# Will this change to a Trainium2 kernel pass its check?

The kernel runs 3 model parts in a row (internlm, longf, tinymoe) on the 8 cores of one Trainium2 chip. It is written with Tile and Bass and kept as a source tree under src/, which a build step joins into one file. The check builds it, runs it in the instruction-level simulator with the race detector on, and compares the outputs with a reference. The source before the change passes.

## The change

~~~diff
--- a/src/common/exchange.py
+++ b/src/common/exchange.py
@@ -3,6 +3,9 @@
 def send(g, to, out, in_, recv, sent):
     pid, rid, mask = to
     g.remote_dma(out, in_, recv, sent, pid, rid, mask)
+PROBE = {}
+def probe(g, arm):
+    signal(g, arm, 0, PROBE[rank(arm)], PROBE["sent"])
 def port(partition):
     return partition % 32 // 4 * 2 + partition // 64
 def dealt(moves, engines, turn, rows):
@@ -16,6 +19,7 @@
         first = turn * max(1, len({p for p, _ in mine}) // 4) % len(mine)
         yield [piece for _, piece in mine[first:] + mine[:first]]
 def send_all(g, arm, moves, recv, sent, own=ALL, rows=4):
+    probe(g, arm)
     transfers = []
     for close in (True, False):
         peers = [p for p in moves if near(arm, p) == close]
--- a/src/main.py
+++ b/src/main.py
@@ -1,7 +1,7 @@
 from contextlib import nullcontext
 from types import SimpleNamespace
 from src import schedule
-from src.common import arena, consts, stream
+from src.common import arena, consts, exchange, stream
 from src.common.types import BF
 from src.internlm import plan as internlm
 from src.longf import plan as longf
@@ -36,6 +36,8 @@
     sems = {n: tc.alloc_semaphore(n, fresh=True) for n in internlm.REMOTE + longf.REMOTE + tinymoe.REMOTE}
     sems |= {n: tc.alloc_semaphore(n) for n in internlm.LOCAL + longf.LOCAL + tinymoe.LOCAL + internlm.SENT + longf.SENT + tinymoe.SENT}
     sems |= {n: tc.alloc_semaphore(n) for n in schedule.SEMAPHORES}
+    exchange.PROBE.update({r: tc.alloc_semaphore(f"probe{r}", fresh=True) for r in range(8)})
+    exchange.PROBE["sent"] = tc.alloc_semaphore("probesent")
     k.s = SimpleNamespace(**sems)
     for name, programs, begun, outputs in schedule.SECTIONS:
         section(k, name, programs, begun and getattr(k.s, begun), {n: getattr(k.s, sem) for n, sem in outputs.items()})
--- a/src/tinymoe/reduce.py
+++ b/src/tinymoe/reduce.py
@@ -1,3 +1,4 @@
+from src.common import exchange
 from src.common.exchange import send_all
 from src.common.routes import CORES, EIGHT, IDS, NEAR, rank
 from src.tinymoe.config import GROUPS, ROWS_OUT, SLICE, SUM_IN, SUM_OUT, TOKENS
@@ -10,6 +11,9 @@
     g, t, s = k.nc.gpsimd, k.t, k.s
     for n in range(GROUPS):
         for arm in g.switch_core_id(n=IDS):
+            if n == 0:
+                g.wait_ge(s.hs, 3)
+                exchange.probe(g, arm)
             g.wait_ge(s.pa if n % 2 else s.pd, n // 2 + 1)
             me, moves = rank(arm), {}
             for odd in (me % 2, 1 - me % 2):
@@ -30,6 +34,8 @@
 def finish_pool(k):
     g, t, s = k.nc.gpsimd, k.t, k.s
     for arm in g.switch_core_id(n=IDS):
+        g.wait_ge(s.x6r, SUM_IN)
+        exchange.probe(g, arm)
         g.wait_ge(s.su, 1)
         me = rank(arm)
         whole, half = SLICE * me + 64 * (me % 2), SLICE * me + 128 * (1 - me % 2)
@@ -43,4 +49,8 @@
     g.nop().then_inc(s.y2d, 1)
     g.wait_ge(s.x6s, SUM_OUT)
     g.wait_ge(s.x7s, EIGHT)
+    for arm in g.switch_core_id(n=IDS):
+        g.wait_ge(exchange.PROBE["sent"], 19 if rank(arm) < 3 else 18)
+        for r in range(8 if rank(arm) == 0 else 0):
+            g.wait_ge(exchange.PROBE[r], 19 if r < 3 else 18)
 
~~~

## Review

The change adds a probe signal at every send_all, at two places in src/tinymoe/reduce.py, and a final count of 18 or 19. This look asks what signal and send_all do in src/common/exchange.py and which arguments signal passes on.

~~~text
$ cat -n src/common/exchange.py | sed -n '1,60p'
1	from concourse.bass_core_rust import Dst, RemoteDMATransfer
2	from src.common.routes import ALL, for_signal, near, rank, route, shares
3	def send(g, to, out, in_, recv, sent):
4	    pid, rid, mask = to
5	    g.remote_dma(out, in_, recv, sent, pid, rid, mask)
6	def port(partition):
7	    return partition % 32 // 4 * 2 + partition // 64
8	def dealt(moves, engines, turn, rows):
9	    visits = {}
10	    for out, in_, base in moves:
11	        for lo in range(0, out.shape[0], rows):
12	            visits.setdefault(port(base + lo), []).append((out[lo : lo + rows], in_[lo : lo + rows]))
13	    pieces = [(p, visits[p][n]) for n in range(max(map(len, visits.values()))) for p in sorted(visits) if n < len(visits[p])]
14	    for e in range(engines):
15	        mine = pieces[e::engines]
16	        first = turn * max(1, len({p for p, _ in mine}) // 4) % len(mine)
17	        yield [piece for _, piece in mine[first:] + mine[:first]]
18	def send_all(g, arm, moves, recv, sent, own=ALL, rows=4):
19	    transfers = []
20	    for close in (True, False):
21	        peers = [p for p in moves if near(arm, p) == close]
22	        for peer, engines in zip(peers, shares(own if close else route(arm, peers[0])[2], len(peers)) if peers else ()):
23	            pid, rid, _ = route(arm, peer)
24	            for engine, pieces in zip(engines, dealt(moves[peer], len(engines), rank(arm), rows)):
25	                pieces = [([in_], [Dst(out, rid=rid, pnc=pid, write_sem=recv)]) for out, in_ in pieces]
26	                transfers.append(RemoteDMATransfer(dma_engine_mask=1 << engine, pieces=pieces))
27	    g.remote_dma_fused(transfers, local_sem=sent)
28	def signal(g, arm, peer, recv, sent):
29	    pid, rid, mask = for_signal(arm, peer)
30	    g.remote_sem_update(recv, sent, pid, rid, mask)
~~~

Lines 28 to 30 of src/common/exchange.py show signal taking its route from for_signal. This look asks which waits, sends and increments stand in src/tinymoe/reduce.py around the places where the change inserts its new waits.

~~~text
$ cat -n src/tinymoe/reduce.py | sed -n '1,60p'
1	from src.common.exchange import send_all
2	from src.common.routes import CORES, EIGHT, IDS, NEAR, rank
3	from src.tinymoe.config import GROUPS, ROWS_OUT, SLICE, SUM_IN, SUM_OUT, TOKENS
4	from src.tinymoe.down import group
5	def copy(k, g, engine):
6	    engine.wait_ge(k.s.yy, g + 1)
7	    dve = engine is k.nc.vector
8	    (engine.tensor_copy if dve else engine.copy)(k.t.part[:, 3 * g : 3 * g + 3].rearrange("p b t -> p (b t)"), group(k, g)).then_inc(k.s.pd if dve else k.s.pa, 1)
9	def scatter_pool(k):
10	    g, t, s = k.nc.gpsimd, k.t, k.s
11	    for n in range(GROUPS):
12	        for arm in g.switch_core_id(n=IDS):
13	            g.wait_ge(s.pa if n % 2 else s.pd, n // 2 + 1)
14	            me, moves = rank(arm), {}
15	            for odd in (me % 2, 1 - me % 2):
16	                whole, lo = 3 * n + 2 * odd, 64 * odd
17	                moves[2 * n + odd] = [(t.got[:, me], t.part[:, whole], 0), (t.goth[:, me], t.part[lo : lo + 64, 3 * n + 1], 0)]
18	            send_all(g, arm, moves, s.x6r, s.x6s)
19	def sum_pe(k):
20	    pe, t, y = k.nc.tensor, k.t, k.bank[5][0:TOKENS, 0:SLICE]
21	    pe.wait_ge(k.s.sl, 4)
22	    pe.wait_ge(k.s.x6r, SUM_IN)
23	    for r in range(CORES):
24	        pe.matmul(y[:, 0:128], t.got[:, r], t.ident, start=r == 0, stop=r == CORES - 1, skip_group_check=True)
25	        last = pe.matmul(y[:, 128:SLICE], t.goth[:, r], t.ident[0:64, 0:64], start=False, stop=r == CORES - 1, skip_group_check=True)
26	    last.then_inc(k.s.sm, 1)
27	def sum_dve(k):
28	    k.nc.vector.wait_ge(k.s.sm, 1)
29	    k.nc.vector.tensor_copy(k.t.tb, k.bank[5][0:TOKENS, 0:SLICE]).then_inc(k.s.su, 1)
30	def finish_pool(k):
31	    g, t, s = k.nc.gpsimd, k.t, k.s
32	    for arm in g.switch_core_id(n=IDS):
33	        g.wait_ge(s.su, 1)
34	        me = rank(arm)
35	        whole, half = SLICE * me + 64 * (me % 2), SLICE * me + 128 * (1 - me % 2)
36	        send_all(g, arm, {0: [(t.y2[:, whole : whole + 128], t.tb[:, 0:128], 0), (t.y2[:, half : half + 64], t.tb[:, 128:SLICE], 0)]}, s.x7r, s.x7s, NEAR)
37	    for arm in g.switch_core_id(n=IDS):
38	        if rank(arm) < 3:
39	            g.wait_ge(s.x5s, ROWS_OUT)
40	        if rank(arm) == 0:
41	            g.wait_ge(s.x7r, EIGHT * CORES)
42	    g.clobber_nop([g.lower_ap(t.y2)])
43	    g.nop().then_inc(s.y2d, 1)
44	    g.wait_ge(s.x6s, SUM_OUT)
45	    g.wait_ge(s.x7s, EIGHT)
~~~

The diff puts one probe at the head of send_all, which stands at lines 18 to 27 of src/common/exchange.py before the change, so send_all gains one probe for each time it is invoked. This look asks where in src/ send_all, signal and switch_core_id appear, so that the probes of each core can be counted.

~~~text
$ grep -rnE 'send_all\(|signal\(|switch_core_id' src
src/tinymoe/reduce.py:12:        for arm in g.switch_core_id(n=IDS):
src/tinymoe/reduce.py:18:            send_all(g, arm, moves, s.x6r, s.x6s)
src/tinymoe/reduce.py:32:    for arm in g.switch_core_id(n=IDS):
src/tinymoe/reduce.py:36:        send_all(g, arm, {0: [(t.y2[:, whole : whole + 128], t.tb[:, 0:128], 0), (t.y2[:, half : half + 64], t.tb[:, 128:SLICE], 0)]}, s.x7r, s.x7s, NEAR)
src/tinymoe/reduce.py:37:    for arm in g.switch_core_id(n=IDS):
src/tinymoe/enter.py:8:    for arm in engine.switch_core_id(n=IDS):
src/tinymoe/enter.py:40:    for arm in k.nc.sync.switch_core_id(n=IDS):
src/tinymoe/enter.py:45:    for arm in g.switch_core_id(n=IDS):
src/tinymoe/enter.py:48:            send_all(g, arm, {peer: [(t.hx[:, rank(arm)], t.hown, 0)] for peer in order(rank(arm))}, s.x5r, s.x5s, NEAR)
src/internlm/plan.py:41:    for arm in k.nc.sync.switch_core_id(n=IDS):
src/internlm/plan.py:51:    for arm in k.nc.sync.switch_core_id(n=IDS):
src/internlm/deliver.py:22:    for arm in g.switch_core_id(n=IDS):
src/internlm/deliver.py:34:    for arm in sp.switch_core_id(n=IDS):
src/internlm/gather.py:6:    for arm in g.switch_core_id(n=IDS):
src/internlm/gather.py:16:            send_all(g, arm, moves, s.x1r1, s.x1s)
src/internlm/gather.py:18:            send_all(g, arm, moves, s.x1r0, s.x1s, NEAR, 16)
src/common/routes.py:23:def for_signal(arm, peer):
src/common/consts.py:31:    for arm in g.switch_core_id(n=IDS):
src/common/exchange.py:18:def send_all(g, arm, moves, recv, sent, own=ALL, rows=4):
src/common/exchange.py:28:def signal(g, arm, peer, recv, sent):
src/common/exchange.py:29:    pid, rid, mask = for_signal(arm, peer)
src/longf/parts.py:14:    for arm in g.switch_core_id(n=IDS):
src/longf/parts.py:20:        send_all(g, arm, moves, s.x4b, s.x4bs)
src/longf/handover.py:7:    for arm in g.switch_core_id(n=IDS):
src/longf/handover.py:11:        send_all(g, arm, {peer: [(t.lx[:, l, me % 2], t.yT[:, 0:3], 0)] for peer in order(me)[::2]}, getattr(s, f"x2r{l}"), s.x2s, NEAR)
src/longf/handover.py:14:    for arm in g.switch_core_id(n=IDS):
src/longf/handover.py:19:        send_all(g, arm, {me ^ 4: inner}, s.x2h, s.x2hs)
src/longf/mlp.py:19:    for arm in g.switch_core_id(n=IDS):
src/longf/mlp.py:23:        send_all(g, arm, {peer: [own] for peer in order(me)[::2]}, s.x4r, s.x4s)
src/longf/finish.py:10:    for arm in g.switch_core_id(n=IDS):
src/longf/finish.py:12:            signal(g, arm, peer, s.y1c, s.y1cs)
src/longf/finish.py:26:    for arm in g.switch_core_id(n=IDS):
src/longf/finish.py:35:    for arm in sp.switch_core_id(n=IDS):
src/longf/scatter.py:6:    for arm in g.switch_core_id(n=IDS):
src/longf/scatter.py:12:        send_all(g, arm, moves, s.x3r, s.x3s)
~~~

The grep listed ten send_all sites and one existing signal site in src/longf/finish.py line 12. This look asks how that existing signal is waited for and counted, and which engine issues it.

~~~text
$ cat -n src/longf/finish.py | sed -n '1,60p'
1	from src.common import layernorm
2	from src.common.exchange import send, signal
3	from src.common.routes import CORES, EIGHT, IDS, order, rank, to_any
4	from src.longf.config import HALO, MIX_OUT, PART_OUT, X1_OUT
5	from src.tinymoe.config import SUM_OUT
6	def ready_pool(k):
7	    g, s = k.nc.gpsimd, k.s
8	    g.wait_ge(s.x4s, X1_OUT)
9	    g.wait_ge(s.x4bs, PART_OUT)
10	    for arm in g.switch_core_id(n=IDS):
11	        for peer in order(0) if rank(arm) == 0 else ():
12	            signal(g, arm, peer, s.y1c, s.y1cs)
13	def pe(k):
14	    layernorm.pair_pe(k, 1)
15	def dve(k):
16	    dve, t, s = k.nc.vector, k.t, k.s
17	    dve.wait_ge(s.zz, 3)
18	    layernorm.stats_dve(k, 1, t.x1)
19	    layernorm.spread_dve(k, 1)
20	    layernorm.centre_dve(k, t.x1, t.vec[:, 2])
21	    layernorm.scale_dve(k, 1, 2, t.y1b, t.vec[:, 3]).then_inc(s.yb, 1)
22	def act(k):
23	    layernorm.deviation_act(k, 1)
24	def pool(k):
25	    g = k.nc.gpsimd
26	    for arm in g.switch_core_id(n=IDS):
27	        g.wait_ge(k.s.yb, 1)
28	        g.wait_ge(k.s.y1c, 1)
29	        send(g, to_any(arm, 0), k.t.y1[:, rank(arm)], k.t.y1b, k.s.y1r, k.s.y1s)
30	def arrived_sp(k):
31	    sp, s = k.nc.sync, k.s
32	    sp.wait_ge(s.x2hs, HALO)
33	    sp.wait_ge(s.x3s, MIX_OUT)
34	    sp.wait_ge(s.y1s, EIGHT)
35	    for arm in sp.switch_core_id(n=IDS):
36	        if rank(arm) == 0:
37	            sp.wait_ge(s.y1cs, CORES)
38	            sp.wait_ge(s.y1r, EIGHT * CORES)
39	            sp.wait_ge(s.x6s, SUM_OUT)
40	    sp.clobber_nop([sp.lower_ap(k.t.y1)])
41	    sp.nop().then_inc(s.y1d, 1)
~~~

Lines 12, 28 and 37 of src/longf/finish.py show the signals from core 0 matched by a wait for 1 on each core and a wait for CORES on the sent count, so each signal likely counts 1. Hazards to close: the total of 18 or 19 against the probes each core issues; a block at the new waits for hs 3 and x6r; an unordered wait on the probe semaphores. This look asks in what order the sections of src/schedule.py stand.

~~~text
$ cat -n src/schedule.py | sed -n '1,80p'
1	from src.order import attention, experts, longf, mlp
2	SECTIONS = (
3	    ("attention", attention.PROGRAMS, "go1", {}),
4	    ("longf", longf.PROGRAMS, "go2", {}),
5	    ("mlp", mlp.PROGRAMS, "go3", {}),
6	    ("experts", experts.PROGRAMS, "go4", {"y2": "y2d"}),
7	    ("arrival", experts.ARRIVAL, None, {"y0": "y0d", "y1": "y1d"}),
8	)
9	SEMAPHORES = ("go1", "go2", "go3", "go4", "y0d", "y1d", "y2d")
~~~

Lines 2 to 8 of src/schedule.py list five sections in order, with experts carrying y2 and arrival carrying y0 and y1. This look asks which programs each section places on which engine, to find how often the gpsimd programs with send_all run.

~~~text
$ grep -rnE . src/order
src/order/experts.py:1:from src.common import warm
src/order/experts.py:2:from src.internlm import deliver
src/order/experts.py:3:from src.longf import finish
src/order/experts.py:4:from src.tinymoe import down, enter, experts, plan, reduce
src/order/experts.py:5:def sp(k):
src/order/experts.py:6:    plan.load_pieces(k, 8, 15)
src/order/experts.py:7:def pe(k):
src/order/experts.py:8:    enter.spread_pe(k)
src/order/experts.py:9:    warm.pe(k, 5, 2)
src/order/experts.py:10:    for e in range(5):
src/order/experts.py:11:        experts.pe(k, "gate", e)
src/order/experts.py:12:        experts.pe(k, "up", e)
src/order/experts.py:13:        if e:
src/order/experts.py:14:            down.pe(k, e - 1)
src/order/experts.py:15:    down.pe(k, 4)
src/order/experts.py:16:    warm.pe(k, 8, 3)
src/order/experts.py:17:    reduce.sum_pe(k)
src/order/experts.py:18:def act(k):
src/order/experts.py:19:    k.nc.scalar.preload_act_table_set("silu_and_others")
src/order/experts.py:20:    for e in range(5):
src/order/experts.py:21:        experts.silu_act(k, e)
src/order/experts.py:22:    for g in (1, 3):
src/order/experts.py:23:        reduce.copy(k, g, k.nc.scalar)
src/order/experts.py:24:def dve(k):
src/order/experts.py:25:    enter.gain_dve(k)
src/order/experts.py:26:    for e in range(5):
src/order/experts.py:27:        experts.hidden_dve(k, e)
src/order/experts.py:28:    for g in (0, 2):
src/order/experts.py:29:        reduce.copy(k, g, k.nc.vector)
src/order/experts.py:30:    reduce.sum_dve(k)
src/order/experts.py:31:def pool(k):
src/order/experts.py:32:    finish.ready_pool(k)
src/order/experts.py:33:    finish.pool(k)
src/order/experts.py:34:    reduce.scatter_pool(k)
src/order/experts.py:35:    reduce.finish_pool(k)
src/order/experts.py:36:PROGRAMS = (sp, pool, pe, act, dve)
src/order/experts.py:37:ARRIVAL = (deliver.arrived_sp, finish.arrived_sp)
src/order/longf.py:1:from src.common import warm
src/order/longf.py:2:from src.internlm import output as first
src/order/longf.py:3:from src.longf import attend, handover, plan, project, scatter
(319 lines in all)
~~~

Lines 31 to 35 of src/order/experts.py place ready_pool, finish.pool, scatter_pool and finish_pool in that order on the pool program, and the listing was cut at the start of src/order/longf.py. This look asks which pool programs src/order/longf.py runs and in what order.

~~~text
$ cat -n src/order/longf.py | sed -n '1,60p'
1	from src.common import warm
2	from src.internlm import output as first
3	from src.longf import attend, handover, plan, project, scatter
4	from src.tinymoe import plan as mplan
5	def sp(k):
6	    handover.out_sp(k)
7	    mplan.load_pieces(k, 1, 3)
8	    plan.load_small(k)
9	    mplan.load_small(k)
10	    plan.load_output(k)
11	    mplan.load_pieces(k, 3, 4)
12	    plan.load_up(k)
13	def pe(k):
14	    first.begin_pe(k, 1)
15	    for b in (3, 4, 5):
16	        first.block_pe(k, 1, b)
17	    warm.pe(k, 14, 6)
18	    for n in range(2):
19	        project.pe(k, n)
20	    for u in (10, 11, 12):
21	        attend.scores_pe(k, u)
22	    first.begin_pe(k, 2)
23	    attend.turn_pe(k, 10)
24	    first.block_pe(k, 2, 6, 0, 8)
25	    attend.turn_pe(k, 11)
26	    attend.mix_pe(k, 10)
27	    first.block_pe(k, 2, 6, 8, 16)
28	    attend.turn_pe(k, 12)
29	    attend.mix_pe(k, 11)
30	    first.block_pe(k, 2, 7, 0, 8)
31	    attend.mix_pe(k, 12)
32	    first.block_pe(k, 2, 7, 8, 16)
33	    for u in (13, 14, 15):
34	        attend.scores_pe(k, u)
35	    attend.turn_pe(k, 13)
36	    for u in (14, 15):
37	        attend.turn_pe(k, u)
38	        attend.mix_pe(k, u - 1)
39	    attend.mix_pe(k, 15)
40	def act(k):
41	    for n in range(2):
42	        project.act(k, n)
43	    for step, u in zip("xxtxttxxtxtt", (10, 11, 10, 12, 11, 12, 13, 14, 13, 15, 14, 15)):
44	        (attend.exp_act if step == "x" else attend.turned_act)(k, u)
45	def dve(k):
46	    first.dve(k, 1)
47	    for n in range(2):
48	        project.dve(k, n)
49	    steps = {"m": attend.max_dve, "w": attend.weigh_dve, "o": attend.mixed_dve}
50	    for step, u in zip("mmwmwowoommwmwowoo", (10, 11, 10, 12, 11, 10, 12, 11, 12, 13, 14, 13, 15, 14, 13, 15, 14, 15)):
51	        steps[step](k, u)
52	def pool(k):
53	    handover.sent_pool(k)
54	    handover.halo_pool(k)
55	    scatter.pool(k)
56	PROGRAMS = (sp, pool, pe, act, dve)
~~~

Lines 52 to 55 of src/order/longf.py place sent_pool, halo_pool and scatter.pool on pool. This look asks what the mlp pool program runs.

~~~text
$ cat -n src/order/mlp.py | sed -n '60,100p'
60	    parts.add_dve(k)
61	    finish.dve(k)
62	    for _ in enter.owners(k.nc.vector):
63	        enter.scale_dve(k)
64	        enter.picked_dve(k)
65	def pool(k):
66	    mlp.share_pool(k)
67	    parts.pool(k, 0)
68	    parts.pool(k, 1)
69	    deliver.pool(k, range(3, 8))
70	    enter.pool(k)
71	    deliver.pool(k, range(3))
72	PROGRAMS = (sp, pool, pe, act, dve)
~~~

The grep placed one send_all in src/tinymoe/enter.py line 48, beneath a condition that was not shown. This look asks which cores reach it, since the change expects 19 for ranks below 3, and who increments hs.

~~~text
$ cat -n src/tinymoe/enter.py | sed -n '1,70p'
1	from src.common import root
2	from src.common.consts import REP
3	from src.common.exchange import send_all
4	from src.common.routes import IDS, NEAR, order, rank
5	from src.common.types import ACT, ALU
6	from src.tinymoe.config import CHUNKS, HALF, ROWS, ROWS_IN, ROWS_OUT, SOURCES
7	def owners(engine):
8	    for arm in engine.switch_core_id(n=IDS):
9	        if rank(arm) < SOURCES:
10	            yield arm
11	def squares_act(k):
12	    k.nc.scalar.wait_ge(k.s.yb, 1)
13	    k.nc.scalar.activation(k.t.xn, k.t.y1b, ACT.Square, accum_out=k.t.ln[:, 4:5]).then_inc(k.s.rq, 1)
14	def pair_pe(k):
15	    k.nc.tensor.wait_ge(k.s.rq, 1)
16	    k.nc.tensor.wait_ge(k.s.yb, 1)
17	    k.nc.tensor.matmul(k.bank[4][:, 388:389], k.t.pair, k.t.ln[:, 4:5], start=True, stop=True).then_inc(k.s.rq, 1)
18	def rms_act(k):
19	    t, rq = k.t, k.s.rq
20	    k.nc.scalar.wait_ge(rq, 2)
21	    root.act(k, rq, 2, k.bank[4][:, 388:389], t.ln[:, 5:6], t.ln[:, 6:7], 1.0 / HALF, t.eps6)
22	def scale_dve(k):
23	    k.nc.vector.wait_ge(k.s.rq, 4)
24	    k.nc.vector.tensor_scalar(k.t.xn, k.t.y1b, k.t.ln[:, 6:7], None, ALU.mult).then_inc(k.s.xs, 1)
25	def pick_pe(k):
26	    pe, t = k.nc.tensor, k.t
27	    pe.wait_ge(k.s.dd, 1)
28	    pe.wait_ge(k.s.xs, 1)
29	    columns = t.xn.rearrange("r (q c) -> r c q", c=CHUNKS)
30	    for c in range(CHUNKS):
31	        for h in range(2):
32	            out = k.bank[7][32 * h : 32 * h + 32, ROWS * c : ROWS * c + ROWS]
33	            last = pe.matmul(out, columns[:, c], t.pick[:, ROWS * h : ROWS * h + ROWS], start=True, stop=True, skip_group_check=True)
34	    last.then_inc(k.s.hp, 1)
35	    pe.wait_ge(k.s.hw, 1)
36	def picked_dve(k):
37	    k.nc.vector.wait_ge(k.s.hp, 1)
38	    k.nc.vector.tensor_copy(k.t.hown.rearrange("p c t -> p (c t)"), k.bank[7][0:64, 0 : ROWS * CHUNKS]).then_inc(k.s.hw, 1)
39	def sent_sp(k):
40	    for arm in k.nc.sync.switch_core_id(n=IDS):
41	        if rank(arm) < SOURCES:
42	            k.nc.sync.wait_ge(k.s.x5s, ROWS_OUT)
43	def pool(k):
44	    g, t, s = k.nc.gpsimd, k.t, k.s
45	    for arm in g.switch_core_id(n=IDS):
46	        if rank(arm) < SOURCES:
47	            g.wait_ge(s.hw, 1)
48	            send_all(g, arm, {peer: [(t.hx[:, rank(arm)], t.hown, 0)] for peer in order(rank(arm))}, s.x5r, s.x5s, NEAR)
49	def spread_pe(k):
50	    pe, t, s = k.nc.tensor, k.t, k.s
51	    pe.wait_ge(s.con, REP)
52	    pe.wait_ge(s.ge, 3)
53	    pe.wait_ge(s.dd, 1)
54	    pe.wait_ge(s.nv, 2)
55	    pe.wait_ge(s.x5r, ROWS_IN)
56	    for r in range(SOURCES):
57	        pe.matmul(k.bank[5 + r][:, 0 : ROWS * CHUNKS], t.rep[0:64, :], t.hx[:, r], start=True, stop=True).then_inc(s.hr, 1)
58	def gain_dve(k):
59	    dve, t = k.nc.vector, k.t
60	    k.stream.wait(dve, "gm")
61	    for r in range(SOURCES):
62	        dve.wait_ge(k.s.hr, r + 1)
63	        rows = k.bank[5 + r][:, 0 : ROWS * CHUNKS].rearrange("p (c t) -> p c t", c=CHUNKS)
64	        dve.tensor_tensor(t.h[:, r], rows, t.gm.unsqueeze(2).to_broadcast([128, CHUNKS, ROWS]), ALU.mult).then_inc(k.s.hs, 1)
~~~

The grep placed two send_all lines in src/internlm/gather.py at 16 and 18. This look asks how often each is reached per core, for the count of probes.

~~~text
$ cat -n src/internlm/gather.py | sed -n '1,40p'
1	from src.common.exchange import send_all
2	from src.common.routes import IDS, NEAR, order, rank
3	from src.internlm.config import FIRST, GROUP, MIX_OUT, OWN, tile_of
4	def pool(k, i):
5	    g, t, s = k.nc.gpsimd, k.t, k.s
6	    for arm in g.switch_core_id(n=IDS):
7	        g.wait_ge(s.me, GROUP * (i + 1))
8	        to, moves = t.mixT[:, rank(arm)], {}
9	        for peer in order(rank(arm)):
10	            if i == 0:
11	                lo = FIRST * (tile_of(peer) - 1)
12	                moves[peer] = [(to[:, h, 0:FIRST], t.mine[:, 0, 128 * h + lo : 128 * h + lo + FIRST], 0) for h in range(GROUP)]
13	            elif i == tile_of(peer):
14	                moves[peer] = [(to[:, h, FIRST:OWN], t.mine[:, i, 128 * h : 128 * h + 128], 0) for h in range(GROUP)]
15	        if i:
16	            send_all(g, arm, moves, s.x1r1, s.x1s)
17	        else:
18	            send_all(g, arm, moves, s.x1r0, s.x1s, NEAR, 16)
19	def sent_pool(k):
20	    k.nc.gpsimd.wait_ge(k.s.x1s, MIX_OUT)
~~~

Lines 5 to 18 of src/internlm/gather.py reach one send_all for each value of i, and line 46 of src/tinymoe/enter.py limits its one to ranks below SOURCES. This look asks how many values of i the pool program of attention passes to gather.pool.

~~~text
$ cat -n src/order/attention.py | sed -n '136,180p'
136	def pool(k):
137	    consts.pool(k)
138	    for half in range(2):
139	        project.sums(k, 0, half, k.nc.gpsimd)
140	    for half in range(2):
141	        project.sums(k, 1, half, k.nc.gpsimd)
142	    gather.pool(k, 0)
143	    for half in range(2):
144	        project.sums(k, 2, half, k.nc.gpsimd)
145	    gather.pool(k, 1)
146	    for half in range(2):
147	        project.sums(k, 3, half, k.nc.gpsimd)
148	    project.sums(k, 4, 0, k.nc.gpsimd)
149	    gather.pool(k, 2)
150	    gather.pool(k, 3)
151	    gather.pool(k, 4)
152	    handover.pool(k)
153	    gather.sent_pool(k)
154	PROGRAMS = (consts.act, sp, pool, pe, act, dve)
~~~

Line 11 of src/tinymoe/reduce.py loops scatter_pool over GROUPS, line 46 of src/tinymoe/enter.py compares with SOURCES, and the new finish_pool wait uses SUM_IN. This look asks the values of these names.

~~~text
$ grep -rnE '^(GROUPS|SOURCES|SUM_IN|SUM_OUT|ROWS_OUT|ROWS_IN|EIGHT|CORES|GROUP|MIX_OUT|X_IN|HALO|X_OUT|PART_OUT|X1_OUT|LOCAL|REMOTE|SENT)\b.*=' src
src/tinymoe/config.py:5:SOURCES, ROWS = 3, 32
src/tinymoe/config.py:8:GROUPS = 4
src/tinymoe/config.py:9:ROWS_IN, ROWS_OUT = SOURCES * 2, 8 * 2
src/tinymoe/config.py:10:SUM_IN = SUM_OUT = 4 * 8 + 4 * 4
src/tinymoe/plan.py:14:LOCAL = "gp gq rq xs hp hw hr hs mg mu sl sb hd dw yy pd pa sm su".split()
src/tinymoe/plan.py:15:REMOTE = ["x5r", "x6r", "x7r"]
src/tinymoe/plan.py:16:SENT = ["x5s", "x6s", "x7s"]
src/main.py:9:EIGHT = ("core_a", "core_b", "hbm")
src/internlm/config.py:4:GROUP = 2
src/internlm/config.py:13:MIX_OUT = 8 * 2 + 2 * 2 * 8 + 2 * 2 * 4
src/internlm/plan.py:16:LOCAL = "idl con sq tx xe acc rp ra ve kt ke sc mx ex rc nm pt te pv me oo ys nt nv".split()
src/internlm/plan.py:17:REMOTE = ["x1r0", "x1r1", "y0r"]
src/internlm/plan.py:18:SENT = ["x1s", "y0s"]
src/common/routes.py:3:CORES = 8
src/common/routes.py:6:EIGHT = 8
src/longf/config.py:13:X_IN, X_OUT, HALO = 2 * 2, 4 * 2, 8
src/longf/plan.py:17:LOCAL = "lk lq ld la xl lo st pr rs ct xb xf xt xv up ge dn dc dd zz yb".split()
src/longf/plan.py:18:REMOTE = ["x2r0", "x2r1", "x2h", "x3r", "x4r", "x4b", "y1c", "y1r"]
src/longf/plan.py:19:SENT = ["x2s", "x2hs", "x3s", "x4s", "x4bs", "y1cs", "y1s"]
~~~

Counted per core: 5 gather, 1 handover, 1 halo, 1 scatter, 1 share, 2 parts, 4 scatter_pool, 1 finish_pool and 2 explicit probes make 18, and 19 below rank 3. The grep for send_all shows for src/longf/scatter.py and src/longf/mlp.py a single send_all line each, indented one level below the line with switch_core_id. Open: a ring limit on the added triggers, of which no line read states a number. Does the changed kernel pass the check?

## Verdict

1. The change sends a semaphore-only signal to core 0 before every send_all and at two places in src/tinymoe/reduce.py, then waits for the totals. No tile moves.
2. Count: src/order/attention.py 142 to 152 gives 5 gather and 1 handover; src/order/longf.py 54 and 55 give halo 1 and scatter 1; src/order/mlp.py 66 to 68 gives share 1 and parts 2; GROUPS = 4 gives 4, finish_pool 1, explicit probes 2. 5+1+1+1+1+2+4+1+2 = 18; src/tinymoe/enter.py 46 to 48 adds 1 for ranks below SOURCES = 3. This matches 19 and 18. src/longf/finish.py 12, 28 and 37 count the signals of core 0 as 1 on each core and as CORES = 8 on the sent side, so each likely adds 1 on both sides.
3. Semaphore race: each receive semaphore has one sender and is awaited at its full total, as is probesent, so no subset of increments meets the wait.
4. Deadlock, hs: src/tinymoe/enter.py 60 to 64 increments it three times on DVE, and src/order/experts.py 25 to 29 puts that ahead of the copy that gives pd, already awaited by pool. x6r: src/tinymoe/reduce.py 22 to 29 already leads su through it.
5. The risk that weighs most is a ring limit on the added triggers. No line read states one; it stays open and is weighed as unlikely.

Forecast: passes.

## The check

~~~text
tile_stack_internlm_longf_tinymoe.py: 44 modules, 1600 lines
Relative error of output 0 in the simulator: 3.439e-03
Relative error of output 1 in the simulator: 5.694e-03
Relative error of output 2 in the simulator: 6.913e-03
1 passed
~~~

## What the pass rests on

The check passed with relative errors up to 6.913e-03, so 18 and 19 were reachable. The safety rests most on the closing waits of core 0 for the full count of each sender, which precede the clear at close. What does lib/concourse/race_detector.pyi state on increments not ordered with a clear?

~~~text
$ grep -rnE 'SemaphoreRace|clear|remote|increment' lib/concourse/race_detector.pyi
(library or docs, not printed)
~~~

Line 42 of lib/concourse/race_detector.pyi names SemaphoreRace as a kind of RaceCondition, and the lines did not show a rule for clears. A wait that ends one count early is the smallest test of the guard. How do the closing wait lines of src/tinymoe/reduce.py stand now, and what follows them?

~~~text
$ cat -n src/tinymoe/reduce.py | sed -n '33,56p'
33	    k.nc.vector.tensor_copy(k.t.tb, k.bank[5][0:TOKENS, 0:SLICE]).then_inc(k.s.su, 1)
34	def finish_pool(k):
35	    g, t, s = k.nc.gpsimd, k.t, k.s
36	    for arm in g.switch_core_id(n=IDS):
37	        g.wait_ge(s.x6r, SUM_IN)
38	        exchange.probe(g, arm)
39	        g.wait_ge(s.su, 1)
40	        me = rank(arm)
41	        whole, half = SLICE * me + 64 * (me % 2), SLICE * me + 128 * (1 - me % 2)
42	        send_all(g, arm, {0: [(t.y2[:, whole : whole + 128], t.tb[:, 0:128], 0), (t.y2[:, half : half + 64], t.tb[:, 128:SLICE], 0)]}, s.x7r, s.x7s, NEAR)
43	    for arm in g.switch_core_id(n=IDS):
44	        if rank(arm) < 3:
45	            g.wait_ge(s.x5s, ROWS_OUT)
46	        if rank(arm) == 0:
47	            g.wait_ge(s.x7r, EIGHT * CORES)
48	    g.clobber_nop([g.lower_ap(t.y2)])
49	    g.nop().then_inc(s.y2d, 1)
50	    g.wait_ge(s.x6s, SUM_OUT)
51	    g.wait_ge(s.x7s, EIGHT)
52	    for arm in g.switch_core_id(n=IDS):
53	        g.wait_ge(exchange.PROBE["sent"], 19 if rank(arm) < 3 else 18)
54	        for r in range(8 if rank(arm) == 0 else 0):
55	            g.wait_ge(exchange.PROBE[r], 19 if r < 3 else 18)
~~~

Lines 52 to 55 of src/tinymoe/reduce.py close the pool program, and line 55 is the wait of core 0 for the full 19 or 18 signals of each sender. What does the check report when that wait asks for one signal fewer?

The full totals at line 55 of src/tinymoe/reduce.py guard the receive semaphores: when core 0 passes them, no probe is still on its way and the clear at the close of the context follows each increment. With 18 and 17 the last probe of each sender, issued at line 42 through send_all, can land before or after the wait and is not ordered with the clear. The kernel should then fail in the race detector with a SemaphoreRace on a probe semaphore of core 0.

~~~diff
--- a/src/tinymoe/reduce.py
+++ b/src/tinymoe/reduce.py
@@ -52,5 +52,5 @@
     for arm in g.switch_core_id(n=IDS):
         g.wait_ge(exchange.PROBE["sent"], 19 if rank(arm) < 3 else 18)
         for r in range(8 if rank(arm) == 0 else 0):
-            g.wait_ge(exchange.PROBE[r], 19 if r < 3 else 18)
+            g.wait_ge(exchange.PROBE[r], 18 if r < 3 else 17)
 
~~~

The kernel should build and run, and the race detector likely stops worker 1 with a SemaphoreRace on one of the semaphores probe0 to probe7, because the last increment of a sender is not ordered with the wait or the clear.

~~~text
tile_stack_internlm_longf_tinymoe.py: 44 modules, 1600 lines
E   concourse.bass_interp.WorkerRaceCondition: Worker process crashed during simulation: 1 (exit code 1)
E   Worker 1 raised bass_rust.SemaphoreRace: Pool (I-23035) waits for semaphore $214 probe0 >= 18, which can be met by core 0 (I-5550) (incremented it to 1), core 0 (I-6070) (incremented it to 2), core 0 (I-6593) (incremented it to 3), core 0 (I-7107) (incremented it to 4), core 0 (I-7621) (incremented it to 5), core 0 (I-8135) (incremented it to 6), core 0 (I-9674) (incremented it to 7), core 0 (I-10683) (incremented it to 8), core 0 (I-11815) (incremented it to 9), core 0 (I-12329) (incremented it to 10), core 0 (I-12843) (incremented it to 11), core 0 (I-13875) (incremented it to 12), core 0 (I-19767) (incremented it to 13), core 0 (I-19769) (incremented it to 14), core 0 (I-20529) (incremented it to 15), core 0 (I-21043) (incremented it to 16), core 0 (I-21557) (incremented it to 17), core 0 (I-22079) (incremented it to 18) and also by core 0 (I-6070) (incremented it to 2), core 0 (I-6593) (incremented it to 3), core 0 (I-7107) (incremented it to 4), core 0 (I-7621) (incremented it to 5), core 0 (I-8135) (incremented it to 6), core 0 (I-9674) (incremented it to 7), core 0 (I-1068
1 failed
~~~

## Why

The change sends probe signals to core 0, and at line 55 of src/tinymoe/reduce.py core 0 waits on probe0 to probe7 for each sender's full total: 19 from ranks below 3, 18 from the others. The changed kernel passed. With every total at line 55 lowered by one, worker 1 raised SemaphoreRace: Pool's wait for probe0 >= 18 could be met by core 0's increments 1 to 18, and also by a set beginning at the second; at 19, all of core 0's 19 increments are needed. The message as printed names no clear. The runs do not isolate probe1 to probe7, the wait on probesent, the new waits on hs and x6r, or fresh=True.

In these runs, waits for the full totals of probe signals held, and totals one lower failed at probe0.

Read before the verdict: src/common/exchange.py:1-60, src/tinymoe/reduce.py:1-60, src/longf/finish.py:1-60, src/schedule.py:1-80, src/order/longf.py:1-60, src/order/mlp.py:60-100, src/tinymoe/enter.py:1-70, src/internlm/gather.py:1-40, src/order/attention.py:136-180.
